# Will this change to a Trainium2 kernel pass its check?

The kernel runs 3 model parts in a row (granite350, mixerl, yuan) on the 8 cores of one Trainium2 chip. It is written with Tile and Bass and kept as a source tree under src/, which a build step joins into one file. The check builds it, runs it in the instruction-level simulator with the race detector on, and compares the outputs with a reference. The source before the change passes.

## The change

~~~diff
--- a/src/common/arena.py
+++ b/src/common/arena.py
@@ -2,7 +2,7 @@
 from src.common.isa import BANK, BF, F32, P
 CONSTS = {
     "ident": ((128,), BF), "mask": ((128,), BF), "mask_t": ((2, 128), BF), "ones": ((128,), F32), "neg": ((128,), F32),
-    "onesb": ((128,), BF), "negb": ((128,), BF), "half": ((8,), F32), "blank": ((512,), BF), "rows": ((128,), BF), "cols": ((60,), F32),
+    "onesb": ((128,), BF), "negb": ((128,), BF), "half": ((8,), F32), "blank": ((512,), BF), "rows": ((128,), BF), "cols": ((28,), F32),
 }
 GRANITE_W = {"g_wo": ((8, 128), BF), "g_wgu": ((8, 512), BF), "g_wd": ((2, 1024), BF)}
 MIXER_W = {"m_wtu": ((3, 512), BF), "m_wtd": ((4, 384), BF), "m_wup": ((8, 512), BF), "m_wdn": ((4, 1024), BF), "m_row": ((5, 128), BF), "m_vec": ((5, 128), BF)}
@@ -12,7 +12,7 @@
     "g_y": ((8, 128), BF), "m_y": ((3, 128), BF), "part": ((3, 1024), BF), "parts": ((3, 8, 128), BF),
 }
 GRANITE_FRONT = {
-    "g_x": ((8, 1024), BF), "g_wqkv": ((8, 256), BF), "g_cs": ((8, 2, 32), BF),     "g_rstd": ((8,), F32), "g_junk": ((1024,), BF), "g_xt": ((2, 8, 128), BF), "g_ss": ((8,), F32), "g_csr": ((2, 32), F32), "g_t1": ((3, 2, 32), F32), "g_t2": ((3, 2, 32), F32),
+    "g_x": ((8, 1024), BF), "g_wqkv": ((8, 256), BF), "g_gain": ((8,), BF), "g_ga": ((8,), F32), "g_cs": ((8, 2, 32), BF),     "g_rstd": ((8,), F32), "g_junk": ((1024,), BF), "g_xt": ((2, 8, 128), BF), "g_ss": ((8,), F32), "g_csr": ((2, 32), F32), "g_t1": ((3, 2, 32), F32), "g_t2": ((3, 2, 32), F32),
     "g_qk": ((2, 192), BF), "g_q": ((8, 2, 128), BF), "g_k": ((1024,), BF), "g_v": ((8, 66), BF), "g_nmx": ((2, 2), F32),
     "g_nm": ((2,), BF), "g_p": ((8, 2, 128), BF), "g_rs": ((2,), F32), "g_mixn": ((128,), BF),
 }
--- a/src/common/columns.py
+++ b/src/common/columns.py
@@ -1,15 +1,13 @@
 from src.common.isa import BF
-ROWS = {"g_a": 0, "g_m": 32, "b_tu": 33, "b_td": 37, "b_up": 40, "y_g": 44}
-GROUPS = [(0, 8), (32, 60)]
-COUNT = 60
-def turn(k, g, bank, at):
+ROWS = {"g_m": 0, "b_tu": 1, "b_td": 5, "b_up": 8, "y_g": 12}
+COUNT = 28
+def turn(k, bank, at):
     nc, m = k.nc, k.t
     pe, act, dve, pool = at
-    a, b = GROUPS[g]
-    turned = bank[:].bitcast(BF)[:, 0 : b - a]
-    nc.tensor.transpose(turned, m.rows[a:b, :], m.ident[a:b, a:b]).then_inc(k.pe, 1)
+    turned = bank[:].bitcast(BF)[:, 0:COUNT]
+    nc.tensor.transpose(turned, m.rows[0:COUNT, :], m.ident[0:COUNT, 0:COUNT]).then_inc(k.pe, 1)
     nc.vector.wait_ge(k.pe, pe + 1)
-    nc.vector.tensor_copy(m.cols[:, a:b], turned).then_inc(k.dve, 1)
+    nc.vector.tensor_copy(m.cols[:], turned).then_inc(k.dve, 1)
     return pe + 1, act, dve + 1, pool
 def col(k, name, i=0):
     return k.t.cols[:, ROWS[name] + i : ROWS[name] + i + 1]
--- a/src/common/consts.py
+++ b/src/common/consts.py
@@ -23,11 +23,8 @@
     nc.vector.wait_ge(k.dve, dve + 6)
     nc.vector.memset(t.g_k[64:65, :], 1.0).then_inc(k.dve, 1)
     nc.vector.memset(t.g_v[:, :, 64:65], 1.0).then_inc(k.dve, 1)
-    nc.gpsimd.memset(t.g_yall0[:], 0.0).then_inc(k.pool, 1)
-    nc.gpsimd.memset(t.m_yall[:], 0.0).then_inc(k.pool, 1)
-    nc.vector.memset(t.g_yall1[:], 0.0).then_inc(k.dve, 1)
     left["ident"], left["masks"], left["operands"] = (k.pool, pool + 2), (k.pool, pool + 5), (k.dve, dve + 9)
-    return pe, act, dve + 10, pool + 7
+    return pe, act, dve + 9, pool + 5
 def fill(k, n, at, left):
     nc = k.nc
     if at[0] == 0:
@@ -36,4 +33,7 @@
     for _ in range(n):
         nc.tensor.matmul(k.banks[FILLED][:], lhsT=k.t.blank[:, 0:128], rhs=k.t.blank[:], start=True, stop=True)
     return at
+def clear(k, i, at, left):
+    k.nc.vector.memset((k.t.g_yall0, k.t.g_yall1, k.t.m_yall)[i][:], 0.0).then_inc(k.dve, 1)
+    return at[0], at[1], at[2] + 1, at[3]
 
--- a/src/common/home.py
+++ b/src/common/home.py
@@ -3,7 +3,7 @@
 ARMS = 128
 ENGINES = (16, 16, 16, 16, 8, 8, 8, 8)
 TOTAL = sum(ENGINES)
-def send(k, sends, before):
+def send(k, sends):
     g = k.nc.gpsimd
     for arm in g.switch_core_id(n=ARMS):
         rank = arm.logical % CORES
@@ -12,5 +12,11 @@
         for ready, slots, block, landed in sends:
             g.wait_ge(*ready)
             g.remote_dma(slots[:, rank], block, landed, k.posted, home.peer_pid, home.peer_routing_id, home.peer_dma_mask)
-        g.wait_ge(k.posted, (before + len(sends)) * ENGINES[rank])
+def landed(k, waits, posts):
+    g = k.nc.gpsimd
+    for arm in g.switch_core_id(n=ARMS):
+        rank = arm.logical % CORES
+        for sem, count in waits if rank == 0 else ():
+            g.wait_ge(sem, count * TOTAL)
+        g.wait_ge(k.posted, posts * ENGINES[rank])
 
--- a/src/common/kit.py
+++ b/src/common/kit.py
@@ -13,5 +13,7 @@
     k.y0_in, k.y2_in = ([nc.alloc_semaphore(f"{n}{i}") for i in range(2)] for n in ("y0_in", "y2_in"))
     k.y1_in, k.h2_in, k.yt_in = (nc.alloc_semaphore(n) for n in ("y1_in", "h2_in", "yt_in"))
     k.fold = nc.alloc_semaphore("fold")
+    k.shown = {n: tc.alloc_semaphore(f"shown {n}", fresh=True) for n in ("g_yall0", "g_yall1", "m_yall", "y_yall0", "y_yall1")}
+    k.end = tc.alloc_semaphore("end", fresh=True)
     return k
 
--- a/src/granite350/front.py
+++ b/src/granite350/front.py
@@ -9,7 +9,7 @@
     nc.tensor.wait_ge(*left["ident"])
     nc.tensor.wait_ge(k.load[f"x{t}"], 16)
     nc.tensor.wait_ge(*left["bank", bank])
-    group.turn(nc, b, [m.g_x[:, t, c * P : c * P + P] for c in range(8)], m.ident).then_inc(k.pe, 1)
+    group.turn(nc, b, [m.g_x[:, t, c::8] for c in range(8)], m.ident).then_inc(k.pe, 1)
     if t % 2 == 0:
         nc.vector.wait_ge(k.pe, pe + 1)
         nc.vector.tensor_copy(to, b).then_inc(k.dve, 1)
--- a/src/granite350/plan.py
+++ b/src/granite350/plan.py
@@ -16,11 +16,11 @@
         return [(f"x{t}", None, m.g_x[:, t], g["x"][t * P : t * P + P]) for t in tiles]
     def row(to, name):
         src = k.ins[name].rearrange("(c p) -> c p", p=P)
-        return "g_a" if to == "g_a" else "rows", None, m.rows[ROWS[to] : ROWS[to] + src.shape[0], :], src
+        return "rows", None, m.rows[ROWS[to] : ROWS[to] + src.shape[0], :], src
     yield from x(0)
-    yield row("g_a", "granite350_g_a")
+    yield "g_a", None, m.g_gain[:], g["g_a"].rearrange("(p c) -> p c", p=P)
     for n, a, b in (("w_q", 0, 128), ("w_k", 128, 192), ("w_v", 192, 256)):
-        yield "w_qkv", None, m.g_wqkv[:, :, a:b], rows(n)
+        yield "w_qkv", None, m.g_wqkv[:, :, a:b], g[n].rearrange("(p c) n -> p c n", p=P)
     for i, n in enumerate(("cos", "sin")):
         yield "cs", None, m.g_cs[:, :, i], rows(n)
     yield from x(1)
--- a/src/granite350/prepare.py
+++ b/src/granite350/prepare.py
@@ -3,21 +3,21 @@
 from src.common.isa import A
 def fold(k, at, left):
     nc, m = k.nc, k.t
-    nc.tensor.wait_ge(*left["ident"])
-    nc.tensor.wait_ge(k.load["g_a"], 16)
-    pe, act, dve, pool = columns.turn(k, 0, k.banks[PEAKS], at)
-    left["bank", PEAKS] = (k.dve, dve)
+    pe, act, dve, pool = at
+    nc.vector.wait_ge(k.load["g_a"], 16)
+    nc.vector.tensor_copy(m.g_ga[:], m.g_gain[:]).then_inc(k.dve, 1)
     nc.vector.wait_ge(k.load["w_qkv"], 48)
-    nc.vector.wait_ge(k.dve, dve)
+    nc.vector.wait_ge(k.dve, dve + 1)
     for c in range(8):
-        nc.vector.tensor_scalar(out=m.g_wqkv[:, c], in0=m.g_wqkv[:, c], scalar1=columns.col(k, "g_a", c), scalar2=None, op0=A.mult).then_inc(k.dve, 1)
-    left["w_qkv"] = (k.dve, dve + 8)
-    return pe, act, dve + 8, pool
+        nc.vector.tensor_scalar(out=m.g_wqkv[:, c], in0=m.g_wqkv[:, c], scalar1=m.g_ga[:, c : c + 1], scalar2=None, op0=A.mult).then_inc(k.dve, 1)
+    left["w_qkv"] = (k.dve, dve + 9)
+    return pe, act, dve + 9, pool
 def others(k, at, left):
     nc = k.nc
+    nc.tensor.wait_ge(*left["ident"])
     nc.tensor.wait_ge(k.load["rows"], 80)
     nc.tensor.wait_ge(*left["bank", PEAKS])
-    at = columns.turn(k, 1, k.banks[PEAKS], at)
+    at = columns.turn(k, k.banks[PEAKS], at)
     left["columns"] = left["bank", PEAKS] = (k.dve, at[2])
     return at
 
--- a/src/main.py
+++ b/src/main.py
@@ -1,5 +1,5 @@
-from src import schedule
-from src.common import arena, exchange, home, kit
+from src import outputs, schedule
+from src.common import arena, exchange, kit
 from src.granite350 import plan as granite_plan
 from src.mixerl import plan as mixer_plan
 from src.yuan import plan as yuan_plan
@@ -9,18 +9,14 @@
     nc = tc.nc
     with arena.slab_of(nc):
         k = kit.open_kit(tc, ins, [*granite_plan.SETS, *mixer_plan.SETS, *yuan_plan.SETS])
-        m = k.t
-        with tc.tile_critical(name="layers"):
+        tensors = {name: x[:] for name, x in vars(k.t).items()}
+        done = {(sem, 1): [tensors.pop(name)] for name, sem in k.shown.items()}
+        done[k.end, 5] = [*tensors.values(), *(b[:] for b in k.banks)]
+        with tc.tile_critical(name="layers", done=done):
             schedule.run(k)
-            for sem, count in ((k.y2_in[0], 2 * exchange.PIECE), (k.y2_in[1], 2 * exchange.PIECE), (k.sent, 39 * exchange.PIECE), (k.told, 22 * exchange.CREDIT)):
-                nc.gpsimd.wait_ge(sem, count)
-            for arm in nc.gpsimd.switch_core_id(n=home.ARMS):
-                if arm.logical % 8 == 0:
-                    for sem in (*k.y0_in, k.y1_in):
-                        nc.gpsimd.wait_ge(sem, home.TOTAL)
-        for (a, b), tiles in zip(granite_plan.OUT, (m.g_yall0, m.g_yall1)):
-            nc.sync.dma_start(out=outs[0].rearrange("(t p) (r d) -> p r t d", p=128, r=8)[:, :, a:b], in_=tiles[:].rearrange("p r (t d) -> p r t d", d=128))
-        nc.sync.dma_start(out=outs[1].rearrange("(t p) (r d) -> p r t d", p=128, r=8), in_=m.m_yall[:].rearrange("p r (t d) -> p r t d", d=128))
-        for i, tiles in enumerate((m.y_yall0, m.y_yall1)):
-            nc.sync.dma_start(out=outs[2][i * 128 : i * 128 + 128], in_=tiles[:].rearrange("p h r d -> p (h r d)"))
+            nc.gpsimd.wait_ge(k.sent, 39 * exchange.PIECE)
+            nc.gpsimd.wait_ge(k.told, 22 * exchange.CREDIT)
+            for engine in (nc.tensor, nc.scalar, nc.vector, nc.gpsimd, nc.sync):
+                engine.drain().then_inc(k.end, 1)
+        outputs.store(k, outs)
 
--- a/src/order.py
+++ b/src/order.py
@@ -1,25 +1,26 @@
 ORDER = [
-    ("consts",), ("squares", 0), ("fill", 7), ("turn", 0), ("scales", 0), ("squares", 1), ("prepare",), ("scales", 1), ("turn", 1), ("project", 0), ("project", 1),
-    ("others",), ("squares", 2), ("split", 0), ("split", 1), ("squares", 4), ("peak", 0, 0), ("turn", 2), ("turn", 3), ("scales", 2), ("row", 0),
-    ("project", 2), ("weights", 0), ("peak", 1, 0), ("squares", 3), ("scales", 3), ("row", 1), ("split", 2), ("norm", 0), ("scales", 4),
-    ("project", 3), ("turn", 4), ("mix", 0), ("weights", 1), ("peak", 2, 0), ("norm", 1), ("peak", 2, 1), ("squares", 6), ("squares", 5),
-    ("split", 3), ("send", 0), ("project", 4), ("row", 2), ("scales", 6), ("scales", 5), ("peak", 3, 0), ("mix", 1), ("weights", 2), ("peak", 3, 1),
-    ("split", 4), ("norm", 2), ("turn", 5), ("resid", 0), ("turn", 6), ("row", 3), ("mix", 2), ("send", 1), ("rturn", 0), ("project", 5),
-    ("peak", 4, 0), ("weights", 3), ("send", 2), ("squares", 7), ("split", 5), ("norm", 3), ("peak", 4, 1), ("resid", 1), ("peak", 4, 2),
-    ("rturn", 1), ("gate", 0), ("peak", 4, 3), ("turn", 7), ("project", 6), ("scales", 7), ("hturn", 0), ("mix", 3), ("send", 3), ("row", 4),
-    ("resid", 2), ("down", 0), ("peak", 5, 0), ("project", 7), ("split", 6), ("peak", 5, 1), ("rturn", 2), ("gate", 1), ("peak", 5, 2),
-    ("weights", 4), ("norm", 4), ("peak", 5, 3), ("hturn", 1), ("resid", 3), ("mix", 4), ("row", 5), ("gate", 2), ("send", 4), ("peak", 6, 0),
-    ("split", 7), ("down", 1), ("peak", 6, 1), ("hturn", 2), ("rturn", 3), ("peak", 6, 2), ("add", 0), ("fold", 0), ("down", 2), ("peak", 6, 3),
-    ("weights", 5), ("row", 6), ("resid", 4), ("peak", 7, 0), ("norm", 5), ("add", 1), ("peak", 7, 1), ("add", 2), ("peak", 7, 2), ("fold", 1),
-    ("mix", 5), ("peak", 7, 3), ("fold", 2), ("weights", 6), ("mstat", 0, 1), ("row", 7), ("mstat", 0, 0), ("send", 5), ("mstat", 0, 2), ("norm", 6),
-    ("resid", 5), ("rturn", 4), ("mix", 6), ("mvec",), ("weights", 7), ("mcenter", 0), ("mscale", 0), ("norm", 7), ("fold", 3), ("mup",), ("mix", 7),
-    ("gate", 3), ("mdn", 0), ("fold", 4), ("mdn", 1), ("mstat", 1, 0), ("send", 6), ("send", 7), ("hturn", 3), ("mdn", 2), ("mstat", 1, 1),
-    ("mstat", 1, 2), ("down", 3), ("gate", 4), ("rturn", 5), ("hturn", 4), ("mcenter", 1), ("mscale", 1), ("add", 3), ("mout",), ("fold", 5),
-    ("down", 4), ("resid", 6), ("gate", 5), ("fold", 6), ("resid", 7), ("fold", 7), ("rturn", 6), ("mcup", 0), ("mcup", 1), ("mcup", 3), ("hturn", 5),
-    ("mcup", 2), ("mcdn", 0), ("mbias",), ("add", 4), ("rturn", 7), ("mcdn", 1), ("gate", 6), ("mcdn", 2), ("madd", 0), ("down", 5), ("mhand", 0),
-    ("madd", 1), ("hturn", 6), ("mhand", 1), ("down", 6), ("gate", 7), ("hturn", 7), ("madd", 2), ("down", 7), ("add", 5), ("add", 6), ("add", 7),
-    ("yscale", 0), ("ygate", 0, 0), ("home", 0), ("yhid", 0, 0), ("yscale", 1), ("ygate", 0, 1), ("yhid", 0, 1), ("ygate", 1, 1), ("yturn", 0),
-    ("ygate", 1, 0), ("yhid", 1, 0), ("yhid", 1, 1), ("ydn", 0, 0), ("yturn", 1), ("ydn", 0, 1), ("ydn", 1, 0), ("yadd", 0, 0), ("home", 1),
-    ("ydn", 1, 1), ("yadd", 1, 0), ("yadd", 0, 1), ("yadd", 1, 1),
+  ("consts",), ("squares", 0), ("fill", 7), ("turn", 0), ("scales", 0), ("squares", 1), ("prepare",), ("scales", 1), ("turn", 1), ("project", 0), ("project", 1),
+  ("others",), ("squares", 2), ("split", 0), ("split", 1), ("squares", 4), ("peak", 0, 0), ("turn", 2), ("turn", 3), ("scales", 2), ("row", 0),
+  ("project", 2), ("weights", 0), ("peak", 1, 0), ("squares", 3), ("scales", 3), ("row", 1), ("split", 2), ("norm", 0), ("scales", 4),
+  ("project", 3), ("turn", 4), ("mix", 0), ("weights", 1), ("peak", 2, 0), ("norm", 1), ("peak", 2, 1), ("squares", 6), ("squares", 5),
+  ("split", 3), ("send", 0), ("project", 4), ("row", 2), ("scales", 6), ("scales", 5), ("peak", 3, 0), ("mix", 1), ("weights", 2), ("peak", 3, 1),
+  ("split", 4), ("norm", 2), ("turn", 5), ("clear", 0), ("resid", 0), ("turn", 6), ("row", 3), ("mix", 2), ("send", 1), ("rturn", 0), ("project", 5),
+  ("peak", 4, 0), ("weights", 3), ("send", 2), ("squares", 7), ("split", 5), ("norm", 3), ("peak", 4, 1), ("clear", 1), ("resid", 1), ("peak", 4, 2),
+  ("rturn", 1), ("gate", 0), ("peak", 4, 3), ("turn", 7), ("project", 6), ("scales", 7), ("hturn", 0), ("mix", 3), ("send", 3), ("row", 4),
+  ("clear", 2), ("resid", 2), ("down", 0), ("peak", 5, 0), ("project", 7), ("split", 6), ("peak", 5, 1), ("rturn", 2), ("gate", 1), ("peak", 5, 2),
+  ("weights", 4), ("norm", 4), ("peak", 5, 3), ("hturn", 1), ("resid", 3), ("mix", 4), ("row", 5), ("gate", 2), ("send", 4), ("peak", 6, 0),
+  ("split", 7), ("down", 1), ("peak", 6, 1), ("hturn", 2), ("rturn", 3), ("peak", 6, 2), ("add", 0), ("fold", 0), ("down", 2), ("peak", 6, 3),
+  ("weights", 5), ("row", 6), ("resid", 4), ("peak", 7, 0), ("norm", 5), ("add", 1), ("peak", 7, 1), ("add", 2), ("peak", 7, 2), ("fold", 1),
+  ("mix", 5), ("peak", 7, 3), ("fold", 2), ("weights", 6), ("mstat", 0, 1), ("row", 7), ("mstat", 0, 0), ("send", 5), ("mstat", 0, 2), ("norm", 6),
+  ("resid", 5), ("rturn", 4), ("mix", 6), ("mvec",), ("weights", 7), ("home", 0), ("mcenter", 0), ("mscale", 0), ("norm", 7), ("fold", 3), ("mup",), ("mix", 7),
+  ("gate", 3), ("mdn", 0), ("fold", 4), ("mdn", 1), ("mstat", 1, 0), ("send", 6), ("send", 7), ("hturn", 3), ("mdn", 2), ("mstat", 1, 1),
+  ("mstat", 1, 2), ("down", 3), ("gate", 4), ("rturn", 5), ("hturn", 4), ("mcenter", 1), ("mscale", 1), ("add", 3), ("mout",), ("fold", 5),
+  ("down", 4), ("resid", 6), ("gate", 5), ("fold", 6), ("resid", 7), ("fold", 7), ("rturn", 6), ("mcup", 0), ("mcup", 1), ("mcup", 3), ("hturn", 5),
+  ("mcup", 2), ("mcdn", 0), ("mbias",), ("add", 4), ("rturn", 7), ("mcdn", 1), ("gate", 6), ("mcdn", 2), ("madd", 0), ("down", 5), ("mhand", 0),
+  ("madd", 1), ("hturn", 6), ("mhand", 1), ("down", 6), ("gate", 7), ("hturn", 7), ("madd", 2), ("down", 7), ("add", 5), ("add", 6), ("add", 7), ("home", 1), ("show", 0),
+  ("yscale", 0), ("ygate", 0, 0), ("yhid", 0, 0), ("yscale", 1), ("ygate", 0, 1), ("yhid", 0, 1), ("ygate", 1, 1), ("yturn", 0),
+  ("ygate", 1, 0), ("yhid", 1, 0), ("yhid", 1, 1), ("ydn", 0, 0), ("yturn", 1), ("ydn", 0, 1), ("ydn", 1, 0), ("yadd", 0, 0), 
+  ("ydn", 1, 1), ("show", 1), ("yadd", 1, 0), ("yadd", 0, 1), ("yadd", 1, 1),
+ ("show", 2),
 ]
 
--- a/src/outputs.py
+++ b/src/outputs.py
@@ -1,12 +1,33 @@
 from src.common import home
+from src.common.exchange import PIECE
 from src.granite350.plan import OUT
 def send(k, g, at, left):
     m, flat = k.t, lambda x: x.rearrange("p t n -> p (t n)")
     if g == 0:
-        home.send(k, [(left["y0", OUT[0][1] - 1], m.g_yall0, flat(m.g_y[:, OUT[0][0] : OUT[0][1]]), k.y0_in[0])], 0)
+        home.send(k, [(left["y0", OUT[0][1] - 1], m.g_yall0, flat(m.g_y[:, OUT[0][0] : OUT[0][1]]), k.y0_in[0])])
     else:
         a, b = OUT[1]
-        last = max(left["y0", t] for t in range(a, b)), max(left["y1", i] for i in range(3))
-        home.send(k, [(last[0], m.g_yall1, flat(m.g_y[:, a:b]), k.y0_in[1]), (last[1], m.m_yall, flat(m.m_y[:]), k.y1_in)], 1)
+        last = max((left["y0", t] for t in range(a, b)), key=lambda x: x[1]), max((left["y1", i] for i in range(3)), key=lambda x: x[1])
+        home.send(k, [(last[0], m.g_yall1, flat(m.g_y[:, a:b]), k.y0_in[1]), (last[1], m.m_yall, flat(m.m_y[:]), k.y1_in)])
     return at
+def show(k, g, at, left):
+    inc = k.nc.gpsimd.sem_inc
+    if g == 0:
+        home.landed(k, [(k.y0_in[0], 1)], 1)
+        inc(k.shown["g_yall0"], 1)
+    elif g == 1:
+        home.landed(k, [(k.y0_in[1], 1), (k.y1_in, 1)], 3)
+        inc(k.shown["g_yall1"], 1)
+        inc(k.shown["m_yall"], 1)
+    else:
+        for i in range(2):
+            k.nc.gpsimd.wait_ge(k.y2_in[i], 2 * PIECE)
+            inc(k.shown[f"y_yall{i}"], 1)
+    return at
+def store(k, outs):
+    m, by_core = k.t, lambda out: out.rearrange("(t p) (r d) -> p r t d", p=128, r=8)
+    for out, (a, b), slots in ((outs[0], OUT[0], m.g_yall0), (outs[0], OUT[1], m.g_yall1), (outs[1], (0, 3), m.m_yall)):
+        k.nc.sync.dma_start(out=by_core(out)[:, :, a:b], in_=slots[:].rearrange("p r (t d) -> p r t d", d=128))
+    for i, slots in enumerate((m.y_yall0, m.y_yall1)):
+        k.nc.sync.dma_start(out=outs[2][i * 128 : i * 128 + 128], in_=slots[:].rearrange("p h r d -> p (h r d)"))
 
--- a/src/schedule.py
+++ b/src/schedule.py
@@ -4,9 +4,9 @@
 from src.mixerl import channels, finish as mixer_finish, norm, plan as mixer_plan, prepare as mixer_prepare, tokens
 from src.yuan import down, fold, gate, plan as yuan_plan
 STEPS = {
-    "consts": consts.emit, "fill": consts.fill, "prepare": prepare.fold, "others": prepare.others, "squares": scales.squares, "scales": scales.scales, "turn": front.turn, "project": front.project, "split": front.split,
+    "consts": consts.emit, "fill": consts.fill, "clear": consts.clear, "prepare": prepare.fold, "others": prepare.others, "squares": scales.squares, "scales": scales.scales, "turn": front.turn, "project": front.project, "split": front.split,
     "peak": attend.peak, "row": attend.row, "weights": attend.weights, "norm": attend.norm, "mix": attend.mix, "send": output.send_mix,
-    "resid": output.residual, "rturn": output.turn, "gate": ffn.gate, "hturn": ffn.turn, "down": ffn.down, "add": granite_finish.add, "home": outputs.send,
+    "resid": output.residual, "rturn": output.turn, "gate": ffn.gate, "hturn": ffn.turn, "down": ffn.down, "add": granite_finish.add, "home": outputs.send, "show": outputs.show,
     "mvec": mixer_prepare.spread, "mstat": norm.stats, "mcenter": norm.center, "mscale": norm.scale, "mup": tokens.up, "mdn": tokens.down,
     "mout": channels.hand_out, "mbias": channels.add_bias, "mcup": channels.up, "mcdn": channels.down, "madd": mixer_finish.add,
     "mhand": mixer_finish.hand_over,
~~~

## Review

The change moves the zeroing of g_yall0, g_yall1 and m_yall from consts to later clear steps on the vector engine, and it splits the final waits on y0_in, y1_in and y2_in into show steps. Which lines of src name these three tiles, the y_yall tiles, and the semaphores posted, y0_in and y1_in?

~~~text
$ grep -rnE 'yall|y0_in|y1_in|y2_in|posted|PEAKS|blank|g_junk' src
src/main.py:15:            for sem, count in ((k.y2_in[0], 2 * exchange.PIECE), (k.y2_in[1], 2 * exchange.PIECE), (k.sent, 39 * exchange.PIECE), (k.told, 22 * exchange.CREDIT)):
src/main.py:19:                    for sem in (*k.y0_in, k.y1_in):
src/main.py:21:        for (a, b), tiles in zip(granite_plan.OUT, (m.g_yall0, m.g_yall1)):
src/main.py:23:        nc.sync.dma_start(out=outs[1].rearrange("(t p) (r d) -> p r t d", p=128, r=8), in_=m.m_yall[:].rearrange("p r (t d) -> p r t d", d=128))
src/main.py:24:        for i, tiles in enumerate((m.y_yall0, m.y_yall1)):
src/outputs.py:6:        home.send(k, [(left["y0", OUT[0][1] - 1], m.g_yall0, flat(m.g_y[:, OUT[0][0] : OUT[0][1]]), k.y0_in[0])], 0)
src/outputs.py:10:        home.send(k, [(last[0], m.g_yall1, flat(m.g_y[:, a:b]), k.y0_in[1]), (last[1], m.m_yall, flat(m.m_y[:]), k.y1_in)], 1)
src/common/kit.py:8:    k.sent, k.told, k.posted = (nc.alloc_semaphore(n) for n in ("sent", "told", "posted"))
src/common/kit.py:13:    k.y0_in, k.y2_in = ([nc.alloc_semaphore(f"{n}{i}") for i in range(2)] for n in ("y0_in", "y2_in"))
src/common/kit.py:14:    k.y1_in, k.h2_in, k.yt_in = (nc.alloc_semaphore(n) for n in ("y1_in", "h2_in", "yt_in"))
src/common/arena.py:5:    "onesb": ((128,), BF), "negb": ((128,), BF), "half": ((8,), F32), "blank": ((512,), BF), "rows": ((128,), BF), "cols": ((60,), F32),
src/common/arena.py:11:    "m_bs": ((2, 3, 6), F32), "m_bg": ((2, 8, 18), F32), "g_yall0": ((8, 384), BF), "g_yall1": ((8, 640), BF), "m_yall": ((8, 384), BF),
src/common/arena.py:15:    "g_x": ((8, 1024), BF), "g_wqkv": ((8, 256), BF), "g_cs": ((8, 2, 32), BF),     "g_rstd": ((8,), F32), "g_junk": ((1024,), BF), "g_xt": ((2, 8, 128), BF), "g_ss": ((8,), F32), "g_csr": ((2, 32), F32), "g_t1": ((3, 2, 32), F32), "g_t2": ((3, 2, 32), F32),
src/common/arena.py:21:    "g_junk1": ((8, 128), BF), "g_x1": ((8, 65), F32), "g_x1g": ((3, 8, 65), F32), "g_hr": ((8,), F32), "g_cc": ((8,), F32),
src/common/arena.py:31:    "y_hidt": ((2, 6, 128), BF), "y_y": ((2, 2, 128), BF), "y_yall0": ((2, 8, 128), BF), "y_yall1": ((2, 8, 128), BF),
src/common/arena.py:38:FRONT, PEAKS, WEIGHTS, MIXED, GATE = (0, 1), 2, (3, 4), 5, (6, 7)
src/common/home.py:14:            g.remote_dma(slots[:, rank], block, landed, k.posted, home.peer_pid, home.peer_routing_id, home.peer_dma_mask)
src/common/home.py:15:        g.wait_ge(k.posted, (before + len(sends)) * ENGINES[rank])
src/common/consts.py:8:    nc.gpsimd.memset(t.blank[:], 0.0).then_inc(k.pool, 1)
src/common/consts.py:26:    nc.gpsimd.memset(t.g_yall0[:], 0.0).then_inc(k.pool, 1)
src/common/consts.py:27:    nc.gpsimd.memset(t.m_yall[:], 0.0).then_inc(k.pool, 1)
src/common/consts.py:28:    nc.vector.memset(t.g_yall1[:], 0.0).then_inc(k.dve, 1)
src/common/consts.py:37:        nc.tensor.matmul(k.banks[FILLED][:], lhsT=k.t.blank[:, 0:128], rhs=k.t.blank[:], start=True, stop=True)
src/granite350/output.py:27:    nc.scalar.activation(out=m.g_junk1[:, t], in_=m.g_x1n[:, t], func=F.Square, scale=2.0**-4, accum_out=stat).then_inc(k.act, 1)
src/granite350/prepare.py:2:from src.common.arena import PEAKS
src/granite350/prepare.py:8:    pe, act, dve, pool = columns.turn(k, 0, k.banks[PEAKS], at)
src/granite350/prepare.py:9:    left["bank", PEAKS] = (k.dve, dve)
src/granite350/prepare.py:19:    nc.tensor.wait_ge(*left["bank", PEAKS])
src/granite350/prepare.py:20:    at = columns.turn(k, 1, k.banks[PEAKS], at)
src/granite350/prepare.py:21:    left["columns"] = left["bank", PEAKS] = (k.dve, at[2])
src/granite350/attend.py:2:from src.common.arena import MIXED, PEAKS, WEIGHTS
src/granite350/attend.py:11:    bank = k.banks[PEAKS]
src/granite350/attend.py:15:    nc.tensor.wait_ge(*left["bank", PEAKS])
src/granite350/attend.py:30:    left["bank", PEAKS] = (k.dve, dve)
src/granite350/attend.py:35:    bank = k.banks[PEAKS]
src/granite350/attend.py:36:    nc.tensor.wait_ge(*left["bank", PEAKS])
src/granite350/attend.py:42:    left["row", t] = left["bank", PEAKS] = (k.act, act + 1)
src/granite350/scales.py:9:    nc.scalar.activation(out=m.g_junk[:], in_=m.g_x[:, t], func=F.Square, scale=2.0**-5, accum_out=m.g_ss[:, t : t + 1]).then_inc(k.act, 1)
src/mixerl/prepare.py:1:from src.common.arena import PEAKS
src/mixerl/prepare.py:9:        bank = k.banks[PEAKS][:, 0 : b - a]
(43 lines in all)
~~~

The grep showed that prepare.py line 9 sets left["bank", PEAKS], line 19 reads it, and the change drops line 9. The old clears stand at consts.py lines 26 to 28. Where does arena.py place each tile, and what do the new g_gain and g_ga and the shorter cols move?

~~~text
$ cat -n src/common/arena.py | sed -n '1,80p'
1	from types import SimpleNamespace
2	from src.common.isa import BANK, BF, F32, P
3	CONSTS = {
4	    "ident": ((128,), BF), "mask": ((128,), BF), "mask_t": ((2, 128), BF), "ones": ((128,), F32), "neg": ((128,), F32),
5	    "onesb": ((128,), BF), "negb": ((128,), BF), "half": ((8,), F32), "blank": ((512,), BF), "rows": ((128,), BF), "cols": ((60,), F32),
6	}
7	GRANITE_W = {"g_wo": ((8, 128), BF), "g_wgu": ((8, 512), BF), "g_wd": ((2, 1024), BF)}
8	MIXER_W = {"m_wtu": ((3, 512), BF), "m_wtd": ((4, 384), BF), "m_wup": ((8, 512), BF), "m_wdn": ((4, 1024), BF), "m_row": ((5, 128), BF), "m_vec": ((5, 128), BF)}
9	YUAN_W = {"y_w": ((8, 1376), BF), "y_wd": ((6, 2048), BF), "y_stage": ((2, 1376), BF), "y_fold": ((2, 688), F32)}
10	KEPT = {
11	    "m_bs": ((2, 3, 6), F32), "m_bg": ((2, 8, 18), F32), "g_yall0": ((8, 384), BF), "g_yall1": ((8, 640), BF), "m_yall": ((8, 384), BF),
12	    "g_y": ((8, 128), BF), "m_y": ((3, 128), BF), "part": ((3, 1024), BF), "parts": ((3, 8, 128), BF),
13	}
14	GRANITE_FRONT = {
15	    "g_x": ((8, 1024), BF), "g_wqkv": ((8, 256), BF), "g_cs": ((8, 2, 32), BF),     "g_rstd": ((8,), F32), "g_junk": ((1024,), BF), "g_xt": ((2, 8, 128), BF), "g_ss": ((8,), F32), "g_csr": ((2, 32), F32), "g_t1": ((3, 2, 32), F32), "g_t2": ((3, 2, 32), F32),
16	    "g_qk": ((2, 192), BF), "g_q": ((8, 2, 128), BF), "g_k": ((1024,), BF), "g_v": ((8, 66), BF), "g_nmx": ((2, 2), F32),
17	    "g_nm": ((2,), BF), "g_p": ((8, 2, 128), BF), "g_rs": ((2,), F32), "g_mixn": ((128,), BF),
18	}
19	GRANITE_FFN = {
20	    "g_xs": ((8, 128), BF), "g_mix": ((8, 128), BF), "g_mixg": ((3, 8, 128), BF), "g_x1n": ((8, 128), F32), "g_x1b": ((2, 128), BF),
21	    "g_junk1": ((8, 128), BF), "g_x1": ((8, 65), F32), "g_x1g": ((3, 8, 65), F32), "g_hr": ((8,), F32), "g_cc": ((8,), F32),
22	    "g_th": ((256,), F32), "g_tmp": ((256,), F32), "g_hid": ((256,), BF), "g_hidt": ((2, 128), BF),
23	}
24	MIXER = {
25	    "m_mv": ((3, 2), F32), "m_rs": ((3,), F32), "m_h": ((3, 128), F32), "m_hb": ((3, 128), BF),
26	    "m_u": ((4, 128), BF), "m_x2": ((3, 128), F32), "m_h2t": ((384,), BF), "m_h2g": ((8, 384), BF), "m_hid": ((4, 384), BF),
27	    "m_junk": ((2, 128), BF), "y_t": ((130,), F32), "y_g": ((8, 130), F32),
28	}
29	YUAN = {
30	    "y_hr": ((2,), F32), "y_cc": ((2,), F32), "y_th": ((2, 688), F32), "y_tmp": ((2, 688), F32), "y_hid": ((2, 688), BF),
31	    "y_hidt": ((2, 6, 128), BF), "y_y": ((2, 2, 128), BF), "y_yall0": ((2, 8, 128), BF), "y_yall1": ((2, 8, 128), BF),
32	}
33	LAYOUT = [
34	    ("consts", CONSTS, None), ("granite_w", GRANITE_W, None), ("mixer_w", MIXER_W, None), ("yuan_w", YUAN_W, None), ("kept", KEPT, None),
35	    ("front", GRANITE_FRONT, None), ("ffn", GRANITE_FFN, None), ("mixer", MIXER, "front"), ("yuan", YUAN, "ffn"),
36	]
37	SIZE = {BF: 2, F32: 4}
38	FRONT, PEAKS, WEIGHTS, MIXED, GATE = (0, 1), 2, (3, 4), 5, (6, 7)
39	HIDDEN, MIXED_UP = (0, 1, 2, 3), (4, 5)
40	FILLED = 2
41	def bytes_of(shape, dtype):
42	    n = SIZE[dtype]
43	    for d in shape:
44	        n *= d
45	    return (n + 31) // 32 * 32
46	def offsets():
47	    base, end, out = {}, 0, {}
48	    for region, tensors, on in LAYOUT:
49	        at = base[region] = end if on is None else base[on]
50	        for name, (shape, dtype) in tensors.items():
51	            out[name] = at
52	            at += bytes_of(shape, dtype)
53	        end = max(end, at)
54	    return out, end
55	def slab_of(nc):
56	    return nc.sbuf_tensor("slab", [P, offsets()[1] // 4], F32)
57	def open_slab(nc):
58	    table, size = offsets()
59	    start = nc.sbuf_base - size
60	    assert start % 32 == 0
61	    return SimpleNamespace(
62	        **{name: nc.alloc_sbuf_tensor_at(name, [P, *shape], dtype, offset=start + table[name])
63	           for _, tensors, _ in LAYOUT for name, (shape, dtype) in tensors.items()})
64	def open_banks(nc):
65	    return [nc.alloc_psum_tensor(f"bank{i}", [P, BANK], F32) for i in range(8)]
~~~

arena.py shows that mixer overlays front: mixer ends at 20128 bytes and g_x plus g_wqkv at 20480, so the inserted g_gain and g_ga lie above it. Hazards now open: clears against remote writes, posted counts mixed by home 1 before show 0, the max key, left for bank PEAKS, the done argument. Where does the library define tile_critical and done?

~~~text
$ grep -rnE 'def tile_critical|done|def alloc_semaphore|fresh' lib/concourse
(library or docs, not printed)
~~~

Which lines of src set or read the entries of left, and which semaphore does each bank entry carry?

~~~text
$ grep -rnE 'left\[|left =|_in\b|sem_inc|drain' src
src/main.py:15:            for sem, count in ((k.y2_in[0], 2 * exchange.PIECE), (k.y2_in[1], 2 * exchange.PIECE), (k.sent, 39 * exchange.PIECE), (k.told, 22 * exchange.CREDIT)):
src/main.py:19:                    for sem in (*k.y0_in, k.y1_in):
src/outputs.py:6:        home.send(k, [(left["y0", OUT[0][1] - 1], m.g_yall0, flat(m.g_y[:, OUT[0][0] : OUT[0][1]]), k.y0_in[0])], 0)
src/outputs.py:9:        last = max(left["y0", t] for t in range(a, b)), max(left["y1", i] for i in range(3))
src/outputs.py:10:        home.send(k, [(last[0], m.g_yall1, flat(m.g_y[:, a:b]), k.y0_in[1]), (last[1], m.m_yall, flat(m.m_y[:]), k.y1_in)], 1)
src/schedule.py:19:    left = {("bank", b): (k.pe, 0) for b in range(8)}
src/schedule.py:20:    left["junk"] = (k.act, 0)
src/common/parts.py:15:    left["bank", banks[0]], left["bank", banks[1]] = (k.dve, dve + 1), (k.act, act + 1)
src/common/parts.py:18:    exchange.scatter(k, k.t.parts[:, s], k.t.part[:, s], k.parts_in[s])
src/common/parts.py:22:    nc.tensor.wait_ge(k.parts_in[s], exchange.PIECE * (q // SLOTS + 1))
src/common/parts.py:23:    nc.tensor.wait_ge(*left["bank", bank])
src/common/parts.py:25:    left["parts read", q] = (k.pe, at[0] + 1)
src/common/parts.py:29:        k.nc.gpsimd.wait_ge(*left["parts read", q])
src/common/kit.py:10:        setattr(k, name + "_in", [nc.alloc_semaphore(f"{name}_in{s}") for s in range(3)])
src/common/kit.py:12:    k.stat_in = [nc.alloc_semaphore(f"stat_in{n}") for n in range(2)]
src/common/kit.py:13:    k.y0_in, k.y2_in = ([nc.alloc_semaphore(f"{n}{i}") for i in range(2)] for n in ("y0_in", "y2_in"))
src/common/kit.py:14:    k.y1_in, k.h2_in, k.yt_in = (nc.alloc_semaphore(n) for n in ("y1_in", "h2_in", "yt_in"))
src/common/consts.py:29:    left["ident"], left["masks"], left["operands"] = (k.pool, pool + 2), (k.pool, pool + 5), (k.dve, dve + 9)
src/common/consts.py:35:    nc.tensor.wait_ge(*left["bank", FILLED])
src/common/exchange.py:4:    assert sent.ins.remote_sem_inc() == PIECE
src/common/exchange.py:7:    assert sent.ins.remote_sem_inc() == PIECE
src/common/exchange.py:10:    assert given.ins.remote_sem_inc() == CREDIT
src/granite350/output.py:7:    nc.gpsimd.wait_ge(*left["mix", t])
src/granite350/output.py:10:    exchange.gather(k, m.g_mixg[:, s], m.g_mix[:, t], k.mix_in[s])
src/granite350/output.py:17:    nc.tensor.wait_ge(k.mix_in[s], exchange.PIECE * (t // SLOTS + 1))
src/granite350/output.py:18:    nc.tensor.wait_ge(*left["bank", GATE[0]])
src/granite350/output.py:28:    left["bank", GATE[0]] = (k.dve, dve + 1)
src/granite350/output.py:29:    left["x1", t], left["mix read", t] = (k.dve, dve + 2), (k.pe, pe + 1)
src/granite350/output.py:35:    nc.tensor.wait_ge(*left["x1", t])
src/granite350/output.py:36:    nc.tensor.wait_ge(*left["bank", GATE[1]])
src/granite350/output.py:38:    nc.scalar.wait_ge(*left["columns"])
src/granite350/output.py:41:    left["bank", GATE[1]] = (k.act, act + 1)
src/granite350/output.py:45:    exchange.gather(k, m.g_x1g[:, s], m.g_x1[:, t], k.x1_in[s])
src/granite350/output.py:47:        nc.gpsimd.wait_ge(*left["mix read", t])
src/granite350/front.py:9:    nc.tensor.wait_ge(*left["ident"])
src/granite350/front.py:11:    nc.tensor.wait_ge(*left["bank", bank])
src/granite350/front.py:16:        left["x turned", t] = left["bank", bank] = (k.dve, dve + 1)
src/granite350/front.py:20:    left["x turned", t] = left["bank", bank] = (k.act, act + 1)
src/granite350/front.py:28:    nc.tensor.wait_ge(*left["x turned", t])
src/granite350/front.py:29:    nc.tensor.wait_ge(*left["w_qkv"])
(133 lines in all)
~~~

The first library grep pointed to tile_critical at tile_rust.pyi line 849 with its done argument at 854; the src grep showed schedule.py line 19 initialises every bank entry to k.pe 0. What does tile_critical demand of done?

~~~text
$ cat -n lib/concourse/tile_rust.pyi | sed -n '845,912p'
(library or docs, not printed)
~~~

The posted hazard also stays open: show 0 waits for one post after home 1 has issued two more. Where do the docs state what the race detector calls a semaphore race, and how increments of several transfers on one semaphore count?

~~~text
$ grep -rnE '[Ss]emaphore race|meet a wait|could (also )?(meet|reach)|different increments|remote_dma.*(order|queue|posted)|done=' docs
(library or docs, not printed)
~~~

The stub showed the signature alone; the docs grep pointed to page 02-tile.md lines 135 to 160. The posted question has no hit there and stays open. Do these rules let the keys shown and end cover the slab?

~~~text
$ cat -n docs/trainium-docs/programming-models/02-tile.md | sed -n '116,170p'
(library or docs, not printed)
~~~

Where do the docs say which increments the detector accepts for the posted wait in show 0?

~~~text
$ grep -rnE 'race detector.*(wait|semaphore|increment)|(wait|semaphore|increment).*race detector|[Rr]ac(e|y).*wait_ge|increments?.*(in any order|unordered|not ordered)|same semaphore' docs/trainium-docs
(library or docs, not printed)
~~~

The key argument in outputs.py also compares counts without semaphores. Which lines set the y0 and y1 entries, and which precede the exchange of resid rows on vector and gpsimd?

~~~text
$ grep -rnE '"y0"|"y1"|"mix", t|gather\(|scatter\(|"columns"|SLOTS|OUT =|x1_in|then_inc|def ' src/granite350
src/granite350/config.py:7:SLOTS = 3
src/granite350/output.py:4:from src.granite350.config import RESIDUAL, SLOTS, TILES
src/granite350/output.py:5:def send_mix(k, t, at, left):
src/granite350/output.py:6:    nc, m, s = k.nc, k.t, t % SLOTS
src/granite350/output.py:7:    nc.gpsimd.wait_ge(*left["mix", t])
src/granite350/output.py:8:    if t >= SLOTS:
src/granite350/output.py:9:        nc.gpsimd.wait_ge(k.mix_ok[s], exchange.CREDIT * (t // SLOTS))
src/granite350/output.py:10:    exchange.gather(k, m.g_mixg[:, s], m.g_mix[:, t], k.mix_in[s])
src/granite350/output.py:12:def residual(k, t, at, left):
src/granite350/output.py:13:    nc, m, s = k.nc, k.t, t % SLOTS
src/granite350/output.py:17:    nc.tensor.wait_ge(k.mix_in[s], exchange.PIECE * (t // SLOTS + 1))
src/granite350/output.py:19:    group.product(nc, b, [(m.g_mixg[:, s, r], m.g_wo[:, r]) for r in range(8)]).then_inc(k.pe, 1)
src/granite350/output.py:22:    nc.vector.scalar_tensor_tensor(out=m.g_x1n[:, t], in0=b, scalar=RESIDUAL, in1=m.g_xs[:, t], op0=A.mult, op1=A.add).then_inc(k.dve, 1)
src/granite350/output.py:24:    nc.vector.tensor_copy(m.g_x1b[:, t % 2], m.g_x1n[:, t]).then_inc(k.dve, 1)
src/granite350/output.py:27:    nc.scalar.activation(out=m.g_junk1[:, t], in_=m.g_x1n[:, t], func=F.Square, scale=2.0**-4, accum_out=stat).then_inc(k.act, 1)
src/granite350/output.py:31:def turn(k, t, at, left):
src/granite350/output.py:32:    nc, m, s = k.nc, k.t, t % SLOTS
src/granite350/output.py:37:    group.turn(nc, b, [m.g_x1b[:, t % 2]], m.ident).then_inc(k.pe, 1)
src/granite350/output.py:38:    nc.scalar.wait_ge(*left["columns"])
src/granite350/output.py:40:    nc.scalar.activation(out=m.g_x1[:, t, 0:64].bitcast(BF), in_=b, func=F.Copy, scale=columns.col(k, "g_m")).then_inc(k.act, 1)
src/granite350/output.py:43:    if t >= SLOTS:
src/granite350/output.py:44:        nc.gpsimd.wait_ge(k.x1_ok[s], exchange.CREDIT * (t // SLOTS))
src/granite350/output.py:45:    exchange.gather(k, m.g_x1g[:, s], m.g_x1[:, t], k.x1_in[s])
src/granite350/output.py:46:    if t + SLOTS < TILES:
src/granite350/front.py:4:def turn(k, t, at, left):
src/granite350/front.py:12:    group.turn(nc, b, [m.g_x[:, t, c * P : c * P + P] for c in range(8)], m.ident).then_inc(k.pe, 1)
src/granite350/front.py:15:        nc.vector.tensor_copy(to, b).then_inc(k.dve, 1)
src/granite350/front.py:19:    nc.scalar.copy(to, b).then_inc(k.act, 1)
src/granite350/front.py:22:def project(k, t, at, left):
src/granite350/front.py:30:    group.product(nc, qkv, [(m.g_xt[:, t % 2, c], m.g_wqkv[:, c]) for c in range(8)]).then_inc(k.pe, 1)
src/granite350/front.py:34:    nc.vector.tensor_scalar(out=m.g_csr[:], in0=m.g_cs[:, t], scalar1=rstd, scalar2=None, op0=A.mult).then_inc(k.dve, 1)
src/granite350/front.py:36:    nc.vector.tensor_scalar(out=m.g_v[:, t, 0:64], in0=qkv[:, 192:256], scalar1=rstd, scalar2=None, op0=A.mult).then_inc(k.dve, 1)
src/granite350/front.py:41:    nc.vector.tensor_tensor(out=m.g_t1[:], in0=z, in1=cos, op=A.mult).then_inc(k.dve, 1)
src/granite350/front.py:42:    nc.vector.tensor_tensor(out=m.g_t2[:, :, 0], in0=z[:, :, 1], in1=sin, op=A.mult).then_inc(k.dve, 1)
src/granite350/front.py:43:    nc.vector.tensor_tensor(out=m.g_t2[:, :, 1], in0=z[:, :, 0], in1=sin, op=A.mult).then_inc(k.dve, 1)
src/granite350/front.py:46:    nc.vector.tensor_tensor(out=qk[:, :, 0], in0=m.g_t1[:, :, 0], in1=m.g_t2[:, :, 0], op=A.subtract).then_inc(k.dve, 1)
src/granite350/front.py:48:    nc.vector.tensor_tensor(out=qk[:, :, 1], in0=m.g_t1[:, :, 1], in1=m.g_t2[:, :, 1], op=A.add).then_inc(k.dve, 1)
src/granite350/front.py:51:def split(k, t, at, left):
src/granite350/front.py:56:    group.turn(nc, bank, [m.g_qk[:, t % 2, h * 64 : h * 64 + 64] for h in range(3)], m.ident).then_inc(k.pe, 1)
src/granite350/front.py:58:    nc.scalar.copy(m.g_q[0:64, t].rearrange("p h n -> p (h n)"), bank[0:64, 0:256]).then_inc(k.act, 1)
(86 lines in all)
~~~

The new order.py has each clear ahead of a resid, whose step increments k.dve (output.py line 22), and the turn step in output.py issues the x1 gather at line 45; the y0 setters were cut off. Which lines of lib define how the simulator reports a wait that unordered increments can meet?

~~~text
$ grep -rnE '[Ss]emaphore ?[Rr]ace|SemRace|unordered inc|increments? (that|which) (can|may|could)|wait_ge.*(race|ambiguous|other increment)|(other|another|different) increment' lib/concourse
(library or docs, not printed)
~~~

The y0 and y1 setters, which the max key in outputs.py compares by count alone, stay open. Which lines of src set left y0 and y1, name the OUT ranges, and mention the loads g_a, rows or w_qkv?

~~~text
$ grep -rnE 'left\["y[01]"|left\["w_qkv|OUT =|g_a"|load\[|g_gain|remote_dma|signal|def (gather|scatter|credit|give)|"columns"|k\.fold|isa\(' src
src/outputs.py:6:        home.send(k, [(left["y0", OUT[0][1] - 1], m.g_yall0, flat(m.g_y[:, OUT[0][0] : OUT[0][1]]), k.y0_in[0])], 0)
src/outputs.py:9:        last = max(left["y0", t] for t in range(a, b)), max(left["y1", i] for i in range(3))
src/common/kit.py:15:    k.fold = nc.alloc_semaphore("fold")
src/common/arena.py:33:LAYOUT = [
src/common/home.py:14:            g.remote_dma(slots[:, rank], block, landed, k.posted, home.peer_pid, home.peer_routing_id, home.peer_dma_mask)
src/common/stream.py:2:ON_ACT = ("g_a", "cs")
src/common/stream.py:8:    queue.dma_start(out=dst, in_=src).then_inc(k.load[name], 16)
src/common/columns.py:2:ROWS = {"g_a": 0, "g_m": 32, "b_tu": 33, "b_td": 37, "b_up": 40, "y_g": 44}
src/common/exchange.py:2:def gather(k, out, mine, landed, pattern="R p f -> S p R f", **sizes):
src/common/exchange.py:3:    sent = k.nc.gpsimd.remote_dma_broadcast_einops(out, mine, remote_sem=landed, local_sem=k.sent, repeat=pattern, sizes=sizes or None)
src/common/exchange.py:5:def scatter(k, out, mine, landed):
src/common/exchange.py:6:    sent = k.nc.gpsimd.remote_dma_broadcast_einops(out, mine, remote_sem=landed, local_sem=k.sent, rearrange="R p (S f) -> S p R f")
src/common/exchange.py:8:def credit(k, sem):
src/granite350/output.py:16:    nc.tensor.wait_ge(k.load["w_o"], 16)
src/granite350/output.py:20:    nc.vector.wait_ge(k.load["xs"], 16)
src/granite350/output.py:38:    nc.scalar.wait_ge(*left["columns"])
src/granite350/front.py:10:    nc.tensor.wait_ge(k.load[f"x{t}"], 16)
src/granite350/front.py:29:    nc.tensor.wait_ge(*left["w_qkv"])
src/granite350/front.py:33:        nc.vector.wait_ge(k.load["cs"], 32)
src/granite350/plan.py:9:OUT = [(0, 3), (3, 8)]
src/granite350/plan.py:10:SETS = {"w_qkv": 3, "g_a": 1, "cs": 2, "xs": 1, "rows": 5, "w_o": 1, "w_gu": 2, "w_d": 1, **{f"x{t}": 1 for t in range(8)}}
src/granite350/plan.py:19:        return "g_a" if to == "g_a" else "rows", None, m.rows[ROWS[to] : ROWS[to] + src.shape[0], :], src
src/granite350/plan.py:21:    yield row("g_a", "granite350_g_a")
src/granite350/finish.py:10:    left["y0", t] = left["bank", GATE[0]] = (k.dve, dve + 1)
src/granite350/ffn.py:13:    nc.tensor.wait_ge(k.load["w_gu"], 32)
src/granite350/ffn.py:37:    nc.tensor.wait_ge(k.load["w_d"], 16)
src/granite350/prepare.py:7:    nc.tensor.wait_ge(k.load["g_a"], 16)
src/granite350/prepare.py:10:    nc.vector.wait_ge(k.load["w_qkv"], 48)
src/granite350/prepare.py:13:        nc.vector.tensor_scalar(out=m.g_wqkv[:, c], in0=m.g_wqkv[:, c], scalar1=columns.col(k, "g_a", c), scalar2=None, op0=A.mult).then_inc(k.dve, 1)
src/granite350/prepare.py:14:    left["w_qkv"] = (k.dve, dve + 8)
src/granite350/prepare.py:18:    nc.tensor.wait_ge(k.load["rows"], 80)
src/granite350/prepare.py:21:    left["columns"] = left["bank", PEAKS] = (k.dve, at[2])
src/granite350/scales.py:7:    nc.scalar.wait_ge(k.load[f"x{t}"], 16)
src/mixerl/tokens.py:8:    nc.tensor.wait_ge(k.load["w_tu"], 48)
src/mixerl/tokens.py:27:    nc.tensor.wait_ge(k.load["w_td"], 32)
src/mixerl/norm.py:9:    nc.vector.wait_ge(*left["y0" if n == 0 else "x2", i])
src/mixerl/channels.py:31:    nc.tensor.wait_ge(k.load["w_up"], 128)
src/mixerl/channels.py:43:    nc.tensor.wait_ge(k.load["w_dn"], 128)
src/mixerl/finish.py:11:    left["y1", i] = left["bank", bank] = (k.dve, dve + 1)
src/mixerl/finish.py:19:    nc.tensor.wait_ge(*left["y1", i])
(51 lines in all)
~~~

The grep showed y0 and y1 carry k.dve (granite350/finish.py line 10, mixerl/finish.py line 11), which closes the max key; the lib grep before it had pointed to race_detector.pyi line 42. Does this stub state when the posted wait of show 0, issued after the sends of home 1, is a semaphore race?

~~~text
$ cat -n lib/concourse/race_detector.pyi | sed -n '1,80p'
(library or docs, not printed)
~~~

The part of the stub that was read names SemaphoreRace but states no rule for it, so the detector's verdict stays likely. Placement, key and columns are closed by lines read; the posted wait of show 0 is not. Does the check report that wait as a semaphore race?

## Verdict

1. Changed: folded gains come from g_gain, the clears move to DVE steps, home.send no longer waits for k.posted, and show steps release the outputs.
2. Memory: arena.py puts mixer on front. Mixer ends at 20128, below g_x plus g_wqkv at 16384 + 4096 = 20480; the new tiles follow them.
3. Values: g_x[:, t, c::8], the (p c) weights and the (p c) gain use one permutation. Column rows are 1 + 4 + 3 + 4 + 16 = 28.
4. Clears: each precedes a resid whose DVE count leads, through output.py lines 22 to 45, to the x1 gather. The remote adds, and so the home writes, depend on it.
5. The max key is harmless: finish.py line 10 and mixerl/finish.py line 11 both use k.dve. Bank PEAKS starts at (k.pe, 0).
6. Heaviest risk: formerly each home step waited for its posts before the next sends, so no later send was outstanding at a wait on k.posted. Now home 0 sends one transfer and home 1 two more, all incrementing k.posted, before show 0 waits for 1 * ENGINES[rank]. With three transfers outstanding, increments of home 1 can meet that wait, and nothing orders them after it. Show 1's wait for 3 is complete, show 0's is not.
7. Open: the detector's rule and the treatment of the slab under done= were not shown. Weighed as smaller than item 6, which likely fires as a semaphore race.

Forecast: semaphore race.

## The check

~~~text
tile_stack_granite350_mixerl_yuan.py: 37 modules, 1037 lines
E   concourse.bass_interp.WorkerRaceCondition: Worker process crashed during simulation: 1 (exit code 1), 2 (exit code 1), 3 (exit code 1), 4 (exit code 1), 5 (exit code 1), 6 (exit code 1), 7 (exit code 1), 8 (exit code 1)
E   Worker 1 raised bass_rust.SemaphoreRace: Pool (I-3580) waits for semaphore $137 posted >= 16, which can be met by Pool (I-1751) (incremented it to 16) and also by Pool (I-2951) (incremented it to 48): on hardware the wait may pass after either.
E   (The other workers' errors are in this exception's `raised`, and on stderr.)
1 failed
~~~

## Finding the cause

The check answered yes: Pool's wait for posted >= 16 can be met by an increment to 16 and by one to 48. In the changed source, where do show 0 and home 1 stand in order.py, and which lines wait on posted?

~~~text
$ grep -rnE '\("home", 1\)|\("show", [012]\)|\("home", 0\)|k\.posted|home\.landed' src
src/outputs.py:16:        home.landed(k, [(k.y0_in[0], 1)], 1)
src/outputs.py:19:        home.landed(k, [(k.y0_in[1], 1), (k.y1_in, 1)], 3)
src/common/kit.py:8:    k.sent, k.told, k.posted = (nc.alloc_semaphore(n) for n in ("sent", "told", "posted"))
src/common/home.py:14:            g.remote_dma(slots[:, rank], block, landed, k.posted, home.peer_pid, home.peer_routing_id, home.peer_dma_mask)
src/common/home.py:21:        g.wait_ge(k.posted, posts * ENGINES[rank])
src/order.py:15:  ("resid", 5), ("rturn", 4), ("mix", 6), ("mvec",), ("weights", 7), ("home", 0), ("mcenter", 0), ("mscale", 0), ("norm", 7), ("fold", 3), ("mup",), ("mix", 7),
src/order.py:20:  ("madd", 1), ("hturn", 6), ("mhand", 1), ("down", 6), ("gate", 7), ("hturn", 7), ("madd", 2), ("down", 7), ("add", 5), ("add", 6), ("add", 7), ("home", 1), ("show", 0),
src/order.py:23:  ("ydn", 1, 1), ("show", 1), ("yadd", 1, 0), ("yadd", 0, 1), ("yadd", 1, 1),
src/order.py:24: ("show", 2),
~~~

The first message concerns posted alone for worker 1. What other race or failure messages does check.log hold for workers 2 to 8, and do all of them name the same wait?

~~~text
$ grep -rnE 'Race|can be met|Worker [0-9] raised|Error|warn' check.log
29:bass_rust.SemaphoreRace: Pool (I-3582) waits for semaphore $137 posted >= 16, which can be met by Pool (I-1754) (incremented it to 16) and also by Pool (I-2956) (incremented it to 48): on hardware the wait may pass after either.
43:bass_rust.SemaphoreRace: Pool (I-3577) waits for semaphore $137 posted >= 8, which can be met by Pool (I-1748) (incremented it to 8) and also by Pool (I-2946) (incremented it to 24): on hardware the wait may pass after either.
57:bass_rust.SemaphoreRace: Pool (I-3584) waits for semaphore $137 posted >= 16, which can be met by Pool (I-1757) (incremented it to 16) and also by Pool (I-2961) (incremented it to 48): on hardware the wait may pass after either.
71:bass_rust.SemaphoreRace: Pool (I-3586) waits for semaphore $137 posted >= 16, which can be met by Pool (I-1760) (incremented it to 16) and also by Pool (I-2966) (incremented it to 48): on hardware the wait may pass after either.
85:bass_rust.SemaphoreRace: Pool (I-3573) waits for semaphore $137 posted >= 8, which can be met by Pool (I-1742) (incremented it to 8) and also by Pool (I-2936) (incremented it to 24): on hardware the wait may pass after either.
99:bass_rust.SemaphoreRace: Pool (I-3571) waits for semaphore $137 posted >= 8, which can be met by Pool (I-1739) (incremented it to 8) and also by Pool (I-2931) (incremented it to 24): on hardware the wait may pass after either.
113:bass_rust.SemaphoreRace: Pool (I-3575) waits for semaphore $137 posted >= 8, which can be met by Pool (I-1745) (incremented it to 8) and also by Pool (I-2941) (incremented it to 24): on hardware the wait may pass after either.
127:bass_rust.SemaphoreRace: Pool (I-3580) waits for semaphore $137 posted >= 16, which can be met by Pool (I-1751) (incremented it to 16) and also by Pool (I-2951) (incremented it to 48): on hardware the wait may pass after either.
141:E   concourse.bass_interp.WorkerRaceCondition: Worker process crashed during simulation: 1 (exit code 1), 2 (exit code 1), 3 (exit code 1), 4 (exit code 1), 5 (exit code 1), 6 (exit code 1), 7 (exit code 1), 8 (exit code 1)
142:E   Worker 1 raised bass_rust.SemaphoreRace: Pool (I-3580) waits for semaphore $137 posted >= 16, which can be met by Pool (I-1751) (incremented it to 16) and also by Pool (I-2951) (incremented it to 48): on hardware the wait may pass after either.
~~~

The log shows that all eight workers name the same wait, posted >= 16 or posted >= 8, against a first count and three times that count; order.py line 20 puts show 0 behind home 1. Does the kernel pass with show 0 ahead of home 1?

The message names Pool's wait for posted >= 16 (>= 8 on four cores), which the increment to 16 or the one to 48 can meet. Each remote_dma of home.py line 14 adds one share to k.posted: home 0 sends one, home 1 two. In src/order.py line 20, show 0 stands behind home 1, so on Pool all three transfers are issued before outputs.py line 16 asks, through home.py line 21, for a single share. Nothing orders the two transfers of home 1 behind that wait, so their increments can meet it before the transfer of home 0 has ended. The change set this off by taking the posted wait out of home.send and placing show 0 after home 1 in the new line 20.

~~~diff
--- a/src/order.py
+++ b/src/order.py
@@ -17,7 +17,7 @@
   ("mstat", 1, 2), ("down", 3), ("gate", 4), ("rturn", 5), ("hturn", 4), ("mcenter", 1), ("mscale", 1), ("add", 3), ("mout",), ("fold", 5),
   ("down", 4), ("resid", 6), ("gate", 5), ("fold", 6), ("resid", 7), ("fold", 7), ("rturn", 6), ("mcup", 0), ("mcup", 1), ("mcup", 3), ("hturn", 5),
   ("mcup", 2), ("mcdn", 0), ("mbias",), ("add", 4), ("rturn", 7), ("mcdn", 1), ("gate", 6), ("mcdn", 2), ("madd", 0), ("down", 5), ("mhand", 0),
-  ("madd", 1), ("hturn", 6), ("mhand", 1), ("down", 6), ("gate", 7), ("hturn", 7), ("madd", 2), ("down", 7), ("add", 5), ("add", 6), ("add", 7), ("home", 1), ("show", 0),
+  ("madd", 1), ("hturn", 6), ("mhand", 1), ("down", 6), ("gate", 7), ("hturn", 7), ("madd", 2), ("down", 7), ("add", 5), ("add", 6), ("add", 7), ("show", 0), ("home", 1),
   ("yscale", 0), ("ygate", 0, 0), ("yhid", 0, 0), ("yscale", 1), ("ygate", 0, 1), ("yhid", 0, 1), ("ygate", 1, 1), ("yturn", 0),
   ("ygate", 1, 0), ("yhid", 1, 0), ("yhid", 1, 1), ("ydn", 0, 0), ("yturn", 1), ("ydn", 0, 1), ("ydn", 1, 0), ("yadd", 0, 0), 
   ("ydn", 1, 1), ("show", 1), ("yadd", 1, 0), ("yadd", 0, 1), ("yadd", 1, 1),
~~~

The race on posted should vanish: the wait for one share now precedes both sends of home 1, and show 1 asks for all three shares. The kernel likely passes, since the transfer of home 0 is sent many steps earlier and the wait should cost little time.

~~~text
tile_stack_granite350_mixerl_yuan.py: 37 modules, 1037 lines
Relative error of output 0 in the simulator: 1.579e-03
Relative error of output 1 in the simulator: 3.309e-03
Relative error of output 2 in the simulator: 4.403e-03
1 passed
~~~

## Why

The changed kernel failed with SemaphoreRace on posted. Each remote_dma in src/common/home.py adds to k.posted; home 0 issues one and home 1 two. The change took the posted wait out of home.send, and src/order.py line 20 put show 0 behind home 1. Pool's wait for one share then followed all three sends, and the messages say that the increment to one share (16, or 8 on four cores) or the one to three shares (48 or 24) can meet it. Swapping show 0 and home 1 in that line, with nothing else altered, made the check pass, which bears this out. In these runs, the wait for the first transfer's share of posted failed when it stood behind the sends of home 1, and held when it stood ahead of them.

Read before the verdict: src/common/arena.py:1-80, lib/concourse/tile_rust.pyi:845-912, docs/trainium-docs/programming-models/02-tile.md:116-170, lib/concourse/race_detector.pyi:1-80.
